# Will this change to a Trainium2 kernel pass its check?

The kernel runs 3 model parts in a row (gemma270, modernb, openelm) on the 8 cores of one Trainium2 chip. It is written with Tile and Bass and kept as a source tree under src/, which a build step joins into one file. The check builds it, runs it in the instruction-level simulator with the race detector on, and compares the outputs with a reference. The source before the change passes.

## The change

~~~diff
--- a/src/common/acttable.py
+++ b/src/common/acttable.py
@@ -20,6 +20,10 @@
         if self.used:
             after(self.core, section, *self.used)
         self.load, self.used = section, [section]
+    def switch(self, func):
+        if SETS[func.name] != self.set:
+            self.set = SETS[func.name]
+            self.core.nc.scalar.preload_act_table_set(self.set)
     def __call__(self, out, in_, func, **kw):
         self.want(func.name)
         done = self.core.nc.scalar.activation(out, in_, func, **kw)
--- a/src/common/gated.py
+++ b/src/common/gated.py
@@ -1,4 +1,4 @@
-from src.common.hw import ALU, BF16, F32, P
+from src.common.hw import ALU, BANK_F32, BF16, F32, P
 from src.common.pipe import Pipe
 LAG = 2
 class Step:
@@ -8,31 +8,38 @@
         sizes = [m for _, m in self.tiles]
         cuts = [i for i in range(len(sizes)) if i == 0 or sizes[i] != sizes[i - 1]] + [len(sizes)]
         return [(slice(a, b), sizes[a]) for a, b in zip(cuts, cuts[1:])]
+def places(pipe, banks):
+    return [(pipe.bank(b, [BANK_F32]), 0, b) for b in banks]
 class Gated:
-    def __init__(self, pipe, steps, n, banks, hid, func, source, out, r=None):
+    def __init__(self, pipe, steps, n, ring, hid, func, source, out, r=None):
         core = pipe.core
-        self.pipe, self.nc, self.steps, self.banks, self.hid, self.func = pipe, core.nc, steps, banks, hid, func
+        self.pipe, self.nc, self.steps, self.ring, self.hid, self.func = pipe, core.nc, steps, ring, hid, func
         self.source, self.out_bank, self.r, self.n = source, out[1], r, n
         most = max(len(s.tiles) for s in steps)
-        ring = [pipe.bank(b, [most * 2 * n]) for b in banks]
         pipe.adopt(out[0], [out[1]])
-        self.views = [[self.view(ring[t % len(ring)], len(s.tiles), j) for j in range(2)] for t, s in enumerate(steps)]
+        self.views = [[self.view(t, len(s.tiles), j) for j in range(2)] for t, s in enumerate(steps)]
         self.acts = [core.tmp("act", [P, most, n], BF16) for _ in range(2)]
         self.gates = [core.tmp("gate", [P, most, n], F32) for _ in range(2)] if r is not None else []
-    def view(self, bank, k, j):
-        return bank[:, 0 : k * 2 * self.n].rearrange("p (f j n) -> p f j n", f=k, j=2)[:, :, j, :]
+        self.projected = [set() for _ in steps]
+    def view(self, t, k, j):
+        tile, at, _ = self.ring[t % len(self.ring)]
+        return tile[:, at : at + k * 2 * self.n].rearrange("p (f j n) -> p f j n", f=k, j=2)[:, :, j, :]
     def bank(self, t):
-        return self.banks[t % len(self.banks)]
-    def project(self, t):
+        return self.ring[t % len(self.ring)][2]
+    def project(self, t, tiles=None):
         s, pe = self.steps[t], self.nc.tensor
+        tiles = [f for f in (range(len(s.tiles)) if tiles is None else tiles) if f not in self.projected[t]]
+        self.projected[t].update(tiles)
         def emit():
-            for f, (_, m) in enumerate(s.tiles):
+            for f in tiles:
+                m = s.tiles[f][1]
                 for j in range(2):
                     pairs = s.projections[f][j]
                     for i, (lhsT, rhs) in enumerate(pairs):
                         mm = pe.matmul(self.views[t][j][0:m, f, :], lhsT, rhs, start=i == 0, stop=i == len(pairs) - 1)
             return mm
-        self.pipe.pe(emit, reads=[self.source, *s.weights], banks=[self.bank(t)])
+        if tiles:
+            self.pipe.pe(emit, reads=[self.source, *s.weights], banks=[self.bank(t)])
     def scale(self, t):
         if self.r is not None:
             k = len(self.steps[t].tiles)
@@ -79,9 +86,9 @@
                     guests.pop(0)()
         for guest in guests:
             guest()
-def feed_forward(core, name, *args, behind=(), **how):
+def feed_forward(core, name, steps, n, banks, *args, behind=(), **how):
     pipe = Pipe(core, name)
-    gated = Gated(pipe, *args, **how)
+    gated = Gated(pipe, steps, n, places(pipe, banks), *args, **how)
     with pipe.section(gated.func, behind):
         gated.run()
     return pipe.anchors
--- a/src/gemma270/ffn.py
+++ b/src/gemma270/ffn.py
@@ -1,21 +1,26 @@
-from src.common.gated import Gated, Step
+from src.common.gated import Gated, Step, places
 from src.common.hw import ACT
 from src.common.matmul import cols
 from src.common.pipe import Pipe
 from src.gemma270.config import DIM_TILES, G_M2, HIDDEN_BANKS, HIDDEN_TILES
 from src.gemma270.project import Residual, add_normed, output_bank
 class Ffn:
-    def __init__(self, core, i, g, behind=(), guests=None):
+    def __init__(self, core, i, g):
         self.core, self.i, self.g = core, i, g
         self.bank, self.acc, self.sums = output_bank(core, g)
-        s, step = f"g{i}.", g.hidden_step
-        h, hid, r = (core.tile(s + t + g.tag) for t in ("h2", "hid", "r2"))
-        steps = [self.step(range(t, t + step), h, hid) for t in range(0, HIDDEN_TILES, step)]
-        pipe = Pipe(core, f"{s}ffn{g.tag}")
-        gated = Gated(pipe, steps, g.size, HIDDEN_BANKS, hid, ACT.Gelu_apprx_tanh, h, (self.bank, g.out_bank), r)
-        with pipe.section(gated.func, behind):
+        self.end = None
+    def gated(self, pipe, ring):
+        g, s = self.g, f"g{self.i}."
+        h, hid, r = (self.core.tile(s + t + g.tag) for t in ("h2", "hid", "r2"))
+        steps = [self.step(range(t, t + g.hidden_step), h, hid) for t in range(0, HIDDEN_TILES, g.hidden_step)]
+        return Gated(pipe, steps, g.size, ring, hid, ACT.Gelu_apprx_tanh, h, (self.bank, g.out_bank), r)
+    def section(self, guests=None):
+        pipe = Pipe(self.core, f"g{self.i}.ffn{self.g.tag}")
+        gated = self.gated(pipe, places(pipe, HIDDEN_BANKS))
+        with pipe.section(gated.func):
             gated.run(guests(pipe) if guests else ())
         self.end = pipe.anchors
+        return self
     def step(self, tiles, h, hid):
         c, s, w = tiles[0] // 4, f"g{self.i}.", self.core.stream
         gate, up, down = (w[f"{s}w_{kind}{c}"] for kind in ("gate", "up", "down"))
--- /dev/null
+++ b/src/gemma270/last.py
@@ -0,0 +1,59 @@
+from src.common.arena import view
+from src.common.hw import ACT, ALU, P
+from src.common.pipe import Pipe
+from src.gemma270.config import A, B, DIM_TILES, G_M2, GROUPS
+N = 32
+SUM_BANK = 1
+def odd(t):
+    return t[..., 0:64].rearrange("p k (i s) -> p k i s", s=2)[..., 1] if len(t.shape) == 3 else t[:, 0:64].rearrange("p (i s) -> p i s", s=2)[..., 1]
+class Last:
+    def __init__(self, core):
+        self.core, self.nc = core, core.nc
+        self.sq, self.z, self.old, self.log, self.r = (core.tile("g.last_" + t) for t in ("sq", "z", "old", "log", "r"))
+        self.ones, self.gains = core.tile("ones"), core.tile("gains")
+    def cut(self, t, g):
+        at = N * GROUPS.index(g)
+        return t[..., at : at + N]
+    def gather(self, g):
+        self.nc.gpsimd.tensor_copy(self.cut(self.old[:], g), odd(self.core.tile("g.x" + g.tag)[:]))
+    def steps(self, pipe, ffn, sums):
+        g, nc = ffn.g, self.nc
+        y, bank = odd(ffn.acc), g.out_bank
+        pipe.adopt(ffn.bank, [bank])
+        eps = self.core.tile(f"g{ffn.i}.eps2{g.tag}")
+        gain = self.core.gain_block(G_M2 + 5 * ffn.i, DIM_TILES, N)
+        sq, z, log = (self.cut(t[:], g) for t in (self.sq, self.z, self.log))
+        def add_up():
+            for k in range(DIM_TILES):
+                done = nc.tensor.matmul(sums[0], self.ones[:], sq[:, k, :], start=k == 0, stop=k == DIM_TILES - 1)
+            return done
+        return [
+            lambda: pipe.act(lambda: nc.scalar.activation(sq, y, ACT.Square), writes=[(self.sq, g.tag)], banks=[bank]),
+            lambda: pipe.pe(add_up, reads=[(self.sq, g.tag), self.ones], banks=[sums[1]]),
+            lambda: pipe.dve(lambda: nc.vector.tensor_tensor(log, sums[0], odd(eps[:]), ALU.add), reads=[eps], writes=[(self.log, g.tag)], banks=[sums[1]]),
+            lambda: pipe.dve(lambda: nc.vector.tensor_tensor(z, y, gain, ALU.mult), reads=[self.gains], writes=[(self.z, g.tag)], banks=[bank]),
+        ]
+    def guests(self, ffn):
+        sums = ffn.bank[:, DIM_TILES * A.size : DIM_TILES * A.size + N], A.out_bank
+        return lambda pipe: self.steps(pipe, ffn, sums)
+    def section(self, ffn):
+        pipe = Pipe(self.core, "g1.last")
+        tile = pipe.bank(SUM_BANK, [512])
+        square, add_up, take, scale = self.steps(pipe, ffn, (tile[:, 0:N], SUM_BANK))
+        act, v, out = self.nc.scalar, self.nc.vector, self.core.tile("m.x")
+        shape = [P, DIM_TILES, 2 * N]
+        with pipe.section(ACT.Exp):
+            square()
+            pipe.fill(tile, SUM_BANK, 1)
+            add_up()
+            take(), scale()
+            pipe.act(lambda: act.activation(self.log[:], self.log[:], ACT.Ln), reads=[self.log], writes=[self.log])
+            pipe.act(lambda: act.activation(self.r[:], self.log[:], ACT.Exp, scale=-0.5), reads=[self.log], writes=[self.r])
+            pipe.fill(tile, SUM_BANK, 4)
+            spread = self.r[:].unsqueeze(1).to_broadcast(shape)
+            pipe.dve(lambda: v.tensor_tensor(self.z[:], self.z[:], spread, ALU.mult), reads=[self.z, self.r], writes=[self.z])
+            for step, to, tiles in ((0, slice(0, 5), slice(0, 5)), (1, slice(5, 6), slice(0, 1))):
+                emit = lambda: v.tensor_tensor(out[:, to], self.old[:, tiles], self.z[:, tiles], ALU.add)
+                pipe.dve(emit, reads=[self.old, self.z], writes=[(out, step)])
+        return pipe.anchors
+
--- a/src/gemma270/plan.py
+++ b/src/gemma270/plan.py
@@ -2,21 +2,27 @@
 from src.common.hw import BF16, F32, I32
 from src.common.stream import rows_of
 from src.gemma270.config import A, DIM_TILES, GROUPS, HIDDEN_TILES, LAYERS, TOKENS
-STAGES = ["g0.front", "g0.first", "g0.attendB", "g0.ffnA", "g0.behindA", "g0.ffnB", "g1.behindB", "g1.ffnA", "g1.behindA", "g1.ffnB", "g1.postB"]
+STAGES = ["g0.front", "g0.first", "g0.attendB", "g0.ffnA", "g0.behindA", "g0.ffnB", "g1.behindB", "g1.behindA", "g1.ffnB", "g1.postB"]
 ATTEND = [("g0.first", "g0.attendB"), ("g1.behindB", "g1.behindA")]
 HOME = [("g0.first", "g0.behindA"), ("g1.behindB", "g1.behindA")]
 MADE = [("g0.front", "g0.front"), ("g0.behindA", "g1.behindB")]
+FFN = [("g0.ffnA", "g0.ffnB"), ("g1.behindA", "g1.ffnB")]
 NEXT = dict(zip(STAGES, STAGES[1:]))
 def buffers():
     n = TOKENS
     b = [
         Buf("g.x_rows", [2, 640], BF16, "load", "g0.front", parts=80),
         Buf("g.turn_rows", [2, 2, 128], BF16, "load", "g0.front", parts=80),
-        Buf("g.cos", [n], F32, "load", "g1.ffnA"),
-        Buf("g.sin", [n], F32, "load", "g1.ffnA"),
+        Buf("g.cos", [n], F32, "load", "g1.behindA"),
+        Buf("g.sin", [n], F32, "load", "g1.behindA"),
         Buf("g.key_pos", [256], I32, "load", "g0.front"),
         Buf("g.mask", [256], BF16, "load", "g1.behindA"),
         Buf("g.go", [1], F32, "load", "end"),
+        Buf("g.last_sq", [DIM_TILES, 64], BF16, "g1.ffnB", "g1.postB"),
+        Buf("g.last_z", [DIM_TILES, 64], F32, "g1.ffnB", "g1.postB"),
+        Buf("g.last_old", [DIM_TILES, 64], F32, "g1.ffnB", "g1.postB"),
+        Buf("g.last_log", [64], F32, "g1.ffnB", "g1.postB"),
+        Buf("g.last_r", [64], F32, "g1.ffnB", "g1.postB"),
         *(Buf(f"g.work_{x}Q", [512], F32, "g0.front", "g0.first") for x in "ab"),
     ]
     for g in GROUPS:
@@ -27,7 +33,7 @@
     for i in range(LAYERS):
         for k, g in enumerate(GROUPS):
             s, t, m = f"g{i}.", g.tag, g.size
-            made, att, home, ffn = MADE[i][k], ATTEND[i][k], HOME[i][k], s + "ffn" + t
+            made, att, home, ffn = MADE[i][k], ATTEND[i][k], HOME[i][k], FFN[i][k]
             b += [
                 Buf(s + "h" + t, [DIM_TILES, m], BF16, made, made),
                 Buf(s + "k" + t, [2, m], BF16, made, home),
@@ -40,7 +46,7 @@
                 Buf(s + "mix" + t, [2, 4, m], BF16, att, home),
                 Buf(s + "h2" + t, [DIM_TILES, m], BF16, home, ffn),
                 Buf(s + "r2" + t, [m], F32, home, ffn),
-                Buf(s + "eps2" + t, [m], F32, home, NEXT[ffn]),
+                Buf(s + "eps2" + t, [m], F32, home, "m.qkv" if i else NEXT[ffn]),
                 Buf(s + "hid" + t, [HIDDEN_TILES, m], BF16, ffn, NEXT[ffn]),
             ]
     return b
--- a/src/gemma270/project.py
+++ b/src/gemma270/project.py
@@ -59,27 +59,6 @@
         self.scaled(self.z)
     def add(self):
         self.pipe.dve(lambda: self.nc.vector.tensor_tensor(self.x[:], self.x[:], self.z[:], ALU.add), reads=[self.x, self.z], writes=[self.x])
-class Last(Residual):
-    def __init__(self, pipe, ffn, sums):
-        core, n, g = pipe.core, 32, ffn.g
-        odd = lambda t: t[..., 0:64].rearrange("p k (i s) -> p k i s", s=2)[..., 1] if len(t.shape) == 3 else t[:, 0:64].rearrange("p (i s) -> p i s", s=2)[:, :, 1]
-        shape = [P, DIM_TILES, n]
-        tiles = core.tmp("sq", shape, BF16), core.tmp("work_a", shape, F32), core.tmp("rstd_ln", [P, n], F32), core.tmp("rstd", [P, n], F32)
-        eps2 = core.tile(f"g{ffn.i}.eps2{g.tag}")
-        super().__init__(pipe, g, (odd(ffn.acc), g.out_bank), sums, G_M2 + 5 * ffn.i, eps2, tiles)
-        self.shape, self.n, self.old, self.eps2_odd = shape, n, odd(self.x[:]), odd(eps2[:])
-        self.sum_view = sums[0][:, sums[1] : sums[1] + n]
-        self.out = core.tile("m.x")
-    def scale(self):
-        gain = self.core.gain_block(self.first_gain, DIM_TILES, self.n)
-        self.pipe.dve(lambda: self.nc.vector.tensor_tensor(self.z[:], self.y, gain, ALU.mult), reads=[self.gains], writes=[self.z], banks=[self.bank])
-    def take(self):
-        emit = lambda: self.nc.vector.tensor_tensor(self.log[:], self.sum_view, self.eps2_odd, ALU.add)
-        self.pipe.dve(emit, reads=[self.plus], writes=[self.log], banks=[self.sum_bank])
-    def add(self):
-        for step, out, tiles in ((0, slice(0, 5), slice(0, 5)), (1, slice(5, 6), slice(0, 1))):
-            emit = lambda: self.nc.vector.tensor_tensor(self.out[:, out, 32:64], self.old[:, tiles], self.z[:, tiles, :], ALU.add)
-            self.pipe.dve(emit, reads=[self.x, self.z], writes=[(self.out, ("B", step))])
 class Output(Residual):
     def __init__(self, pipe, i, g, y, sums, tiles):
         view_of = view(y[0], DIM_TILES, g.size, start=y[1])
--- a/src/gemma270/stretches.py
+++ b/src/gemma270/stretches.py
@@ -2,7 +2,7 @@
 from src.common.pipe import Pipe
 from src.gemma270.attend import BANK_KEYS, Attention
 from src.gemma270.config import A, B, DIM_TILES
-from src.gemma270.project import Last, Output, norm_tiles
+from src.gemma270.project import Output, norm_tiles
 from src.gemma270.qkv import KeysValues, Queries
 def finish(out, before=lambda: None, between=lambda: None):
     out.square()
@@ -185,37 +185,25 @@
         kv.value()
         q.square(pipe, 0)
     return pipe.anchors, q
-def behind_a(core, i, ffn):
-    pipe = Pipe(core, f"g{i}.behindA")
+def turn_queries(core, q):
+    pipe = Pipe(core, "g1.turnB")
+    q.adopt(pipe)
+    with pipe.section():
+        for part in range(len(q.places)):
+            for step in q.turn(pipe, part):
+                step()
+def behind_a(core, ffn):
+    pipe = Pipe(core, "g1.behindA")
     wide, two = pipe.bank(0, [3 * BANK_KEYS]), pipe.bank(4, [2 * BANK_KEYS])
-    att = WideAttention(pipe, i, wide, two, ffn.bank)
-    res = ffn.residual(pipe, (two, 768, 5), norm_tiles(core, A.size))
-    out = Output(pipe, i, B, (wide, 1024, 2), (two, 800, 5), norm_tiles(core, B.size))
-    with pipe.section(ACT.Exp):
-        res.square()
-        att.run(
-            scores=lambda: (res.scale(), res.add_up()),
-            top=res.take,
-            scores3=lambda: pipe.fill(ffn.bank, 3, 3),
-            top3=res.rstd,
-            normalize3=lambda: (res.norm(), res.add()),
-        )
+    gated = ffn.gated(pipe, [(wide, 0, 0), (wide, 512, 1), (two, 0, 4)])
+    att = WideAttention(pipe, 1, wide, two, ffn.bank)
+    out = Output(pipe, 1, B, (wide, 1024, 2), (two, 800, 5), norm_tiles(core, B.size))
+    with pipe.section(ACT.Exp):
+        att.run(scores3=lambda: pipe.fill(ffn.bank, 3, 3))
         out.project()
-        finish(out, lambda: pipe.fill(two, 4, 2), lambda: pipe.fill(two, 4, 10))
-    return pipe.anchors
-def last(core, ffn):
-    pipe = Pipe(core, "g1.last")
-    sums = pipe.bank(1, [BANK_KEYS])
-    pipe.adopt(ffn.bank, [B.out_bank])
-    res = Last(pipe, ffn, (sums, 0, 1))
-    with pipe.section(ACT.Exp):
-        res.square()
-        pipe.fill(sums, 1, 1)
-        res.add_up()
-        res.scale()
-        res.take()
-        res.rstd()
-        pipe.fill(sums, 1, 4)
-        res.norm(), res.add()
-    return pipe.anchors
+        rest = lambda: (gated.project(0), gated.project(1), gated.project(2, range(2)))
+        finish(out, lambda: gated.project(0, range(2)), rest)
+        core.act.switch(gated.func)
+        gated.run()
+    ffn.end = pipe.anchors
 
--- a/src/modernb/plan.py
+++ b/src/modernb/plan.py
@@ -12,7 +12,7 @@
         Buf("m.key_pos", [512], I32, "late", "late"),
         Buf("m.gap", [512], F32, "late", "late"),
         Buf("m.mask", [512], BF16, "late", "m.att"),
-        Buf("m.x", [DIM_TILES, n], BF16, "g1.behindA", "m.att"),
+        Buf("m.x", [DIM_TILES, n], BF16, "g1.postB", "m.att"),
         Buf("m.x1", [DIM_TILES, n], F32, "m.att", "m.ffn"),
         Buf("m.xb", [DIM_TILES, n], BF16, "m.att", "m.att"),
         Buf("m.h", [DIM_TILES, n], BF16, "m.qkv", "m.qkv"),
--- a/src/modernb/qkv.py
+++ b/src/modernb/qkv.py
@@ -8,11 +8,6 @@
 PART = [P, HALF, TOKENS]
 def exchange(core):
     return Exchange(core, [core.tile("m.keys"), core.tile("m.vals")], 2)
-def take(core, engine):
-    src = core.tile("g.xA")[:].rearrange("p k (i s) -> p k i s", s=2)[:, :, :, 1]
-    dst = core.tile("m.x")[:, :, 0:32]
-    engine.tensor_copy(dst[:, 0:5, :], src)
-    engine.tensor_copy(dst[:, 5, :], src[:, 0, :])
 class Turned:
     def __init__(self, pipe, weight, scale, plain, rotated):
         core = pipe.core
@@ -48,11 +43,11 @@
     def __init__(self, core):
         self.core, self.nc = core, core.nc
         pipe = self.pipe = Pipe(core, "m.front")
-        self.banks = {b: pipe.bank(b, [512]) for b in (0, 1, 3, 4, 5, 6, 7)}
+        self.banks = {b: pipe.bank(b, [512]) for b in (0, 1, 4, 5, 6, 7)}
         place = lambda b: (self.banks[b], b)
         self.k, self.v, self.q, self.h, x = (core.tile("m." + t) for t in ("k", "v", "q", "h", "x"))
         self.norm = LayerNorm(pipe, self.h, x, x, G_A, place(6))
-        self.keys = Turned(pipe, core.stream["m.w_k"], 1.0, place(5), place(3))
+        self.keys = Turned(pipe, core.stream["m.w_k"], 1.0, place(5), place(6))
         self.queries = Turned(pipe, core.stream["m.w_q"], 0.125, place(4), place(7))
         self.a, self.b = [core.tmp("m_a", PART, F32, 2) for _ in range(2)], [core.tmp("m_b", PART, F32, 2) for _ in range(2)]
     def key(self, half):
--- a/src/schedule.py
+++ b/src/schedule.py
@@ -7,6 +7,7 @@
 from src.gemma270 import config as g_config, front as g_front, load as g_load, output as g_output, plan as g_plan, qkv as g_qkv, stretches
 from src.gemma270.config import A, B
 from src.gemma270.ffn import Ffn
+from src.gemma270.last import Last
 from src.modernb import attend as m_attend, config as m_config, ffn as m_ffn, load as m_load, plan as m_plan, qkv as m_qkv
 from src.openelm import attend as o_attend, cache as o_cache, config as o_config, ffn as o_ffn, output as o_output, plan as o_plan, project as o_project, qkv as o_qkv
 STAGES = ["load"] + g_plan.STAGES[:3] + ["late"] + g_plan.STAGES[3:]
@@ -79,34 +80,36 @@
     end = stretches.attend_b(core)
     with behind(core, *end):
         late_tables(core)
-    _, q = stretches.between(core, Ffn(core, 0, A))
+    _, q = stretches.between(core, Ffn(core, 0, A).section())
     ex = g_qkv.exchange(core, 1)
     g_qkv.send(core, 1, A, ex)
     core.stream.release("g0.w_o")
-    ffn = Ffn(core, 0, B, guests=lambda pipe: q.guests(pipe, [0]))
+    ffn = Ffn(core, 0, B).section(lambda pipe: q.guests(pipe, [0]))
     core.stream.release(*g_plan.gated_weights(0))
     return ffn, ex
 def second_layer(core, before, ex):
     _, q = stretches.behind_b(core, 1, before)
     sent = g_qkv.send(core, 1, B, ex)
     ex.close()
-    core.stream.hold(core.tile("g1.keysB"), core.tile("g1.valsB"))
     core.stream.under_way(2)
     core.stream.queue([*m_plan.weights(core.ins)[2:], *o_plan.cache(core)])
     core.stream.release("g1.w_k", "g1.w_v", "g1.w_q")
-    ffn = Ffn(core, 1, A, guests=lambda pipe: q.guests(pipe, [0, 1]))
-    stretches.behind_a(core, 1, ffn)
+    stretches.turn_queries(core, q)
+    a, b = Ffn(core, 1, A), Ffn(core, 1, B)
+    stretches.behind_a(core, a)
+    core.stream.release("g1.w_o")
+    last = Last(core)
     with behind(core, sent):
-        m_qkv.take(core, core.nc.gpsimd)
+        for g in (A, B):
+            last.gather(g)
         for name in ("m.q", "o.q"):
             core.nc.gpsimd.memset(core.tile(name)[:], 0.0)
     ex = m_qkv.exchange(core)
-    core.stream.release("g1.w_o")
-    ffn = Ffn(core, 1, B)
+    b.section(last.guests(a))
     core.stream.release(*g_plan.gated_weights(1))
-    stretches.last(core, ffn)
-    return ffn, ex
-def modernb(core, before, ex):
+    last.section(b)
+    return (a, b), ex
+def modernb(core, ffns, ex):
     weights = o_plan.weights(core.ins)
     end = m_qkv.front(core)
     m_qkv.send(core, ex)
@@ -116,7 +119,8 @@
     core.stream.hold_sent(core.tile("m.k"), core.tile("m.v"))
     core.stream.queue(weights[:5])
     with behind(core, *end):
-        before.add(warm=False)
+        for ffn in ffns:
+            ffn.add(warm=False)
         for g in (A, B):
             g_output.rows(core, g, (0, 3))
         for n in range(5):
~~~

## Review

The diff moves the second layer's group A feed-forward into behind_a, which shares banks 0, 1 and 4 with attention through a ring over the tiles wide and two, and it drops bank 3 from the modernb front. How does Pipe in src/common/pipe.py order bank and tile accesses, and what do bank, adopt and section do when one tile spans several banks?

~~~text
$ cat -n src/common/pipe.py | sed -n '1,80p'
1	from contextlib import contextmanager
2	from src.common.hw import BANK_BYTES, BANK_F32, F32, width
3	from src.common.order import after
4	PE, DVE, ACTE = "pe", "dve", "act"
5	class Pipe:
6	    def __init__(self, core, name):
7	        self.core, self.name = core, name
8	        nc = core.nc
9	        self.engines = {PE: nc.tensor, DVE: nc.vector, ACTE: nc.scalar}
10	        if core.pipe_sems is None:
11	            core.pipe_sems = {e: core.tc.alloc_semaphore(f"pipe_{e}") for e in self.engines}
12	        self.sem = core.pipe_sems
13	        self.count = dict.fromkeys(self.engines, 0)
14	        self.seen = {e: dict.fromkeys(self.engines, 0) for e in self.engines}
15	        self.knew = {}
16	        self.parts = {}
17	        self.bank_users = {}
18	        self.bank_tiles = {}
19	        self.used = {}
20	        self.anchors = []
21	    def bank(self, first, shape, dtype=F32):
22	        tile = self.core.arena.bank(first, shape, dtype)
23	        size = width(dtype)
24	        for n in shape:
25	            size *= n
26	        return self.adopt(tile, range(first, first + -(-size // BANK_BYTES)))
27	    def adopt(self, tile, banks):
28	        for b in banks:
29	            self.bank_tiles.setdefault(b, []).append(tile)
30	        return tile
31	    @contextmanager
32	    def section(self, func=None, behind=()):
33	        core, done = self.core, {}
34	        with core.tc.tile_critical(name=self.name, done=done) as section:
35	            if func is not None:
36	                core.act.enter(section, func)
37	            yield
38	            for tile, steps in self.used.values():
39	                for e, n in steps.items():
40	                    done.setdefault((self.sem[e], n), []).append(tile)
41	            for e, n in self.count.items():
42	                if n:
43	                    done.setdefault((self.sem[e], n), [])
44	        after(core, section, *behind)
45	        nc = core.nc
46	        self.anchors = [nc.tensor.nop(), nc.vector.nop(), nc.scalar.nop()]
47	        for x in self.anchors:
48	            after(core, x, section)
49	    def cells(self, item):
50	        tile, part = item if isinstance(item, tuple) else (item, None)
51	        mine = self.parts.setdefault(id(tile), {})
52	        cell = mine.setdefault(part, [None, {}])
53	        return tile, cell, list(mine.values()) if part is None else [cell] + ([mine[None]] if None in mine else [])
54	    def needs(self, e, reads, writes, banks):
55	        out = {}
56	        def want(f, n):
57	            if n > self.seen[e][f]:
58	                out[f] = max(out.get(f, 0), n)
59	        for x in reads:
60	            for writer, _ in self.cells(x)[2]:
61	                if writer and (writer[0] != e or e != PE):
62	                    want(*writer)
63	        for x in writes:
64	            for writer, readers in self.cells(x)[2]:
65	                for f, n in [*([writer] if writer else []), *readers.items()]:
66	                    if f != e or e != PE:
67	                        want(f, n)
68	        for b in banks:
69	            for f, n in self.bank_users.get(b, {}).items():
70	                if f != e:
71	                    want(f, n)
72	        covered = lambda f, n: any(g != f and self.knew[g, m].get(f, 0) >= n for g, m in out.items())
73	        return {f: n for f, n in out.items() if not covered(f, n)}
74	    def step(self, e, emit, reads=(), writes=(), banks=(), single=True):
75	        engine = self.engines[e]
76	        needs = sorted(self.needs(e, reads, writes, banks).items())
77	        for f, n in needs:
78	            for g, m in {**self.knew[f, n], f: n}.items():
79	                self.seen[e][g] = max(self.seen[e][g], m)
80	        carried = needs.pop() if needs and single and e != PE else None
~~~

Pipe orders bank users only between different engines inside one Pipe (lines 68 to 71); across sections it relies on tile_critical and on arena.bank tiles (line 22). Among the hazards opened are shared bytes of the g.last_* and m.x buffers, and banks released or reallocated while the accumulators live. How does src/common/arena.py place buffers by stage and hand out banks?

~~~text
$ cat -n src/common/arena.py | sed -n '1,80p'
1	from src.common.hw import BANK_BYTES, BANK_F32, BF16, F32, P, width
2	SBUF_BYTES = 207 * 1024
3	SCRATCH_BYTES = 30 * 1024
4	class Buf:
5	    def __init__(self, name, shape, dtype, first, last, parts=P):
6	        self.name, self.shape, self.dtype, self.first, self.last, self.parts = name, list(shape), dtype, first, last, parts
7	        size = width(dtype)
8	        for n in shape:
9	            size *= n
10	        self.bytes = -(-size // 32) * 32
11	        self.offset = None
12	def lay_out(bufs, stages):
13	    order = {s: i for i, s in enumerate(stages)}
14	    top, done = 0, []
15	    for b in sorted(bufs, key=lambda b: -b.bytes):
16	        lo, hi = order[b.first], order[b.last]
17	        assert lo <= hi, b.name
18	        near = sorted((d for d in done if order[d.first] <= hi and order[d.last] >= lo), key=lambda d: d.offset)
19	        at = 0
20	        for d in near:
21	            if at + b.bytes <= d.offset:
22	                break
23	            at = max(at, d.offset + d.bytes)
24	        b.offset = at
25	        done.append(b)
26	        top = max(top, at + b.bytes)
27	    return top
28	class Arena:
29	    def __init__(self, tc, stack, bufs, stages):
30	        self.bufs = {b.name: b for b in bufs}
31	        assert len(self.bufs) == len(bufs)
32	        self.fixed = lay_out(bufs, stages)
33	        self.ring_bytes = (SBUF_BYTES - SCRATCH_BYTES - self.fixed) // 64 * 64
34	        assert self.ring_bytes > 0
35	        self.sbuf = stack.enter_context(tc.sbuf_pool(name="arena", bufs=1))
36	        self.psum = stack.enter_context(tc.psum_pool(name="banks", bufs=1))
37	        self.at = 0
38	        self.count = 0
39	        self.tiles = {}
40	    def tile(self, name):
41	        if name not in self.tiles:
42	            b = self.bufs[name]
43	            self.tiles[name] = self.sbuf.tile([b.parts, *b.shape], b.dtype, name=f"a_{b.name}", tag=f"a_{b.name}", offset=b.offset)
44	        return self.tiles[name]
45	    def chunk(self, name, shape, dtype=BF16, parts=P):
46	        at, self.at = self.last_chunk = self.next_chunk(shape, dtype)
47	        return self.sbuf.tile([parts, *shape], dtype, name=f"w_{name}", tag=f"w_{name}", offset=self.fixed + at)
48	    def next_chunk(self, shape, dtype=BF16):
49	        size = width(dtype)
50	        for n in shape:
51	            size *= n
52	        size = -(-size // 64) * 64
53	        at = self.at if self.at + size <= self.ring_bytes else 0
54	        return at, at + size
55	    def bank(self, first, shape, dtype=F32, parts=P):
56	        size = width(dtype)
57	        for n in shape:
58	            size *= n
59	        banks = -(-size // BANK_BYTES)
60	        assert first + banks <= 8
61	        self.count += 1
62	        whole = self.psum.tile([P, banks * BANK_F32 * 4 // width(dtype)], dtype, name=f"b{first}_{self.count}", tag=f"b{first}_{self.count}", offset=first * BANK_BYTES)
63	        return whole
64	def view(tile, *dims, parts=P, start=0):
65	    n = 1
66	    for d in dims:
67	        n *= d
68	    flat = tile[0:parts, start : start + n]
69	    if len(dims) == 1:
70	        return flat
71	    names = "abcd"[: len(dims)]
72	    return flat.rearrange(f"p ({' '.join(names)}) -> p {' '.join(names)}", **dict(zip(names, dims)))
~~~

lay_out lets two Bufs share bytes when their stage spans do not meet (lines 16 to 23), and bank places a PSUM tile at first times BANK_BYTES (line 62) with no check of its own against live tiles. From the GROUPS import in plan.py and last.py: what are size, hidden_step, out_bank of A and B, and HIDDEN_BANKS, that decide which banks are shared?

~~~text
$ cat -n src/gemma270/config.py | sed -n '1,45p'
1	LAYERS = 2
2	DIM_TILES = 5
3	DIM = 640
4	HEADS = 4
5	HEAD = 256
6	HIDDEN_TILES = 16
7	EPS = 1e-6
8	TOKENS = 160
9	class Group:
10	    def __init__(self, tag, first, size, hidden_step, **banks):
11	        self.tag, self.first, self.size = tag, first, size
12	        self.cols = slice(first, first + size)
13	        self.blocks = size // 32
14	        self.first_block = first // 32
15	        self.key_tiles = size // 16
16	        self.hidden_step = hidden_step
17	        self.out_bank, self.sum_bank, self.query_banks = banks["out"], banks["sums"], banks["queries"]
18	A = Group("A", 0, 64, 4, out=3, sums=3, queries=(6,))
19	B = Group("B", 64, 96, 2, out=2, sums=1, queries=(6, 2))
20	GROUPS = (A, B)
21	HIDDEN_BANKS = (0, 1, 7)
22	KEY_BANK, VALUE_BANK = 4, 5
23	G_A, G_QN, G_KN, G_A2, G_M, G_M2 = 0, 10, 14, 18, 28, 38
24	def gain_row(ins, name, first, count):
25	    return ins[f"gemma270_{name}"].rearrange("l (k p) -> (l k) p", p=128), first, count, 1
26	def early_gains(ins):
27	    return [gain_row(ins, *x) for x in (("g_a", G_A, 10), ("g_kn", G_KN, 4), ("g_qn", G_QN, 4))]
28	def late_gains(ins):
29	    return [gain_row(ins, *x) for x in (("g_a2", G_A2, 10), ("g_m", G_M, 10), ("g_m2", G_M2, 10))]
~~~

Group A has out bank 3 and group B out bank 2 (lines 18 and 19), and behind_a takes wide over banks 0 to 2. In the diff Ffn.__init__ calls output_bank, and Ffn(core, 1, B) is now built before behind_a builds wide. What does output_bank in src/gemma270/project.py allocate and when?

~~~text
$ cat -n src/gemma270/project.py | sed -n '60,125p'
60	    def add(self):
61	        self.pipe.dve(lambda: self.nc.vector.tensor_tensor(self.x[:], self.x[:], self.z[:], ALU.add), reads=[self.x, self.z], writes=[self.x])
62	class Last(Residual):
63	    def __init__(self, pipe, ffn, sums):
64	        core, n, g = pipe.core, 32, ffn.g
65	        odd = lambda t: t[..., 0:64].rearrange("p k (i s) -> p k i s", s=2)[..., 1] if len(t.shape) == 3 else t[:, 0:64].rearrange("p (i s) -> p i s", s=2)[:, :, 1]
66	        shape = [P, DIM_TILES, n]
67	        tiles = core.tmp("sq", shape, BF16), core.tmp("work_a", shape, F32), core.tmp("rstd_ln", [P, n], F32), core.tmp("rstd", [P, n], F32)
68	        eps2 = core.tile(f"g{ffn.i}.eps2{g.tag}")
69	        super().__init__(pipe, g, (odd(ffn.acc), g.out_bank), sums, G_M2 + 5 * ffn.i, eps2, tiles)
70	        self.shape, self.n, self.old, self.eps2_odd = shape, n, odd(self.x[:]), odd(eps2[:])
71	        self.sum_view = sums[0][:, sums[1] : sums[1] + n]
72	        self.out = core.tile("m.x")
73	    def scale(self):
74	        gain = self.core.gain_block(self.first_gain, DIM_TILES, self.n)
75	        self.pipe.dve(lambda: self.nc.vector.tensor_tensor(self.z[:], self.y, gain, ALU.mult), reads=[self.gains], writes=[self.z], banks=[self.bank])
76	    def take(self):
77	        emit = lambda: self.nc.vector.tensor_tensor(self.log[:], self.sum_view, self.eps2_odd, ALU.add)
78	        self.pipe.dve(emit, reads=[self.plus], writes=[self.log], banks=[self.sum_bank])
79	    def add(self):
80	        for step, out, tiles in ((0, slice(0, 5), slice(0, 5)), (1, slice(5, 6), slice(0, 1))):
81	            emit = lambda: self.nc.vector.tensor_tensor(self.out[:, out, 32:64], self.old[:, tiles], self.z[:, tiles, :], ALU.add)
82	            self.pipe.dve(emit, reads=[self.x, self.z], writes=[(self.out, ("B", step))])
83	class Output(Residual):
84	    def __init__(self, pipe, i, g, y, sums, tiles):
85	        view_of = view(y[0], DIM_TILES, g.size, start=y[1])
86	        super().__init__(pipe, g, (view_of, y[2]), sums, G_A2 + 5 * i, None, tiles)
87	        s = f"g{i}."
88	        self.second_gain, self.weight = G_M + 5 * i, self.core.stream[s + "w_o"]
89	        self.mix, self.h, self.r2, self.eps2 = (self.core.tile(s + t + g.tag) for t in ("mix", "h2", "r2", "eps2"))
90	    def project(self, tiles=range(DIM_TILES)):
91	        def emit():
92	            for o in tiles:
93	                done = chain(self.core, self.y[:, o, :], [(self.weight[:, 2 * a + e, cols(o)], self.mix[:, e, a, :]) for a in range(4) for e in range(2)])
94	            return done
95	        self.pipe.pe(emit, reads=[self.mix, self.weight], banks=[self.bank])
96	    def add_normed(self):
97	        self.square(), self.add_up(), self.scale(), self.rstd(), self.norm(), self.add()
98	    def second(self):
99	        self.times(self.h[:], self.h, self.x[:], self.second_gain, reads=[self.x])
100	    def second_square(self):
101	        self.squares(self.x[:], reads=[self.x])
102	    def second_rstd(self):
103	        self.factors(self.r2)
104	        emit = lambda: self.nc.vector.tensor_scalar(self.eps2[:], self.sum_view, DIM * EPS, (DIM * EPS) ** 2, ALU.mult, ALU.add)
105	        self.pipe.dve(emit, writes=[self.eps2], banks=[self.sum_bank])
106	def add_normed(core, g, ps, sums, last, first_gain, plus=None, warm=True):
107	    n, x, v = g.size, core.tile("g.x" + g.tag), core.nc.vector
108	    shape = [P, DIM_TILES, n]
109	    sums = core.arena.bank(g.sum_bank, [n])[:, 0:n] if sums is None else sums
110	    core.warm.fill(last, 600 * warm)
111	    done = norms.column_sums(core, sums, norms.squares(core, ps, [DIM_TILES, n]), DIM_TILES)
112	    core.warm.fill(done, 2400 * warm)
113	    z = core.tmp("work_a", shape, F32)
114	    v.tensor_tensor(z[:], ps, core.gain_block(first_gain, DIM_TILES, n), ALU.mult)
115	    r = norms.rstd(core, sums, DIM, EPS, plus=plus)
116	    v.tensor_tensor(z[:], z[:], r[:].unsqueeze(1).to_broadcast(shape), ALU.mult)
117	    v.tensor_tensor(x[:], x[:], z[:], ALU.add)
~~~

Lines 60 to 117 did not show output_bank; they show add_normed taking arena.bank(g.sum_bank) when sums is None (line 109), which is bank 3 for A and 1 for B. Where is output_bank defined, and which other places in src/ allocate PSUM banks around the second layer and the modernb front?

~~~text
$ grep -rnE 'output_bank|\.bank\(|\.adopt\(|sums is None|\.sums\b|add_normed\(' src
src/modernb/norm.py:8:        self.sums, self.bank = [sums[0][:, TOKENS * j : TOKENS * (j + 1)] for j in range(2)], sums[1]
src/modernb/norm.py:16:                done = self.nc.tensor.matmul(self.sums[j], self.ones[:], tile[:, k, :], start=k == 0, stop=k == DIM_TILES - 1)
src/modernb/norm.py:22:        emit = lambda: self.nc.vector.scalar_tensor_tensor(self.c[:], self.sums[0].unsqueeze(1).to_broadcast(SHAPE), -1.0 / DIM, self.x[:], ALU.mult, ALU.add)
src/modernb/norm.py:31:        self.pipe.act(lambda: act.activation(self.log[:], self.sums[1], ACT.Ln, bias=self.eps), reads=[self.core.tile("eps")], writes=[self.log], banks=[self.bank])
src/modernb/output.py:6:    ps = view(core.arena.bank(6, [768], BF16), DIM_TILES, 128)
src/modernb/ffn.py:12:    bank = core.arena.bank(OUT_BANK, [DIM_TILES * TOKENS])
src/modernb/attend.py:13:        self.s = [pipe.bank(b, [512]) for b in SCORE_BANKS]
src/modernb/attend.py:14:        self.turned = [view(pipe.bank(b, [512], BF16), KEY_TILES, P) for b in TURN_BANKS]
src/modernb/attend.py:15:        self.mixed = [core.arena.bank(b, [512]) for b in MIX_BANKS]
src/modernb/attend.py:17:            pipe.adopt(tile, self.mix_halves(b - MIX_BANKS[0]))
src/modernb/load.py:11:    ps = view(core.arena.bank(3, [2 * TOKENS], BF16), 2, TOKENS)
src/modernb/qkv.py:51:        self.banks = {b: pipe.bank(b, [512]) for b in (0, 1, 3, 4, 5, 6, 7)}
src/common/warm.py:15:        zeros, out = self.operand(), self.core.arena.bank(BANK, [BANK_F32])
src/common/warm.py:20:        out = core.arena.bank(BANK, [BANK_F32]) if n else None
src/common/pipe.py:22:        tile = self.core.arena.bank(first, shape, dtype)
src/common/pipe.py:26:        return self.adopt(tile, range(first, first + -(-size // BANK_BYTES)))
src/common/gated.py:17:        ring = [pipe.bank(b, [most * 2 * n]) for b in banks]
src/common/gated.py:18:        pipe.adopt(out[0], [out[1]])
src/common/gated.py:35:        self.pipe.pe(emit, reads=[self.source, *s.weights], banks=[self.bank(t)])
src/common/gated.py:41:            self.pipe.dve(emit, reads=[self.r], writes=[gate], banks=[self.bank(t)])
src/common/gated.py:49:        self.pipe.act(emit, reads=[src] if scaled else [], writes=[act], banks=[] if scaled else [self.bank(t)], single=len(s.groups()) == 1)
src/common/gated.py:57:        self.pipe.dve(emit, reads=[act], writes=[(self.hid, t)], banks=[self.bank(t)], single=len(s.groups()) == 1)
src/common/consts.py:63:    ps = core.arena.bank(6, [n], BF16)
src/common/rope.py:11:    out = core.arena.bank(bank, [n])[:, 0:n]
src/gemma270/stretches.py:20:    y, one, two, mix = (pipe.bank(b, [BANK_KEYS]) for b in (3, 4, 5, 6))
src/gemma270/stretches.py:23:    queries.adopt(pipe)
src/gemma270/stretches.py:46:    sums, y, one, two, mix = (pipe.bank(b, [BANK_KEYS]) for b in (1, 3, 4, 5, 6))
src/gemma270/stretches.py:140:    wide, two, mix = pipe.bank(0, [3 * BANK_KEYS]), pipe.bank(4, [2 * BANK_KEYS]), pipe.bank(3, [BANK_KEYS])
src/gemma270/stretches.py:147:    kv_sums, y, key, value, res_sums, sums = (pipe.bank(b, [BANK_KEYS]) for b in (1, 2, 4, 5, 6, 7))
src/gemma270/stretches.py:190:    wide, two = pipe.bank(0, [3 * BANK_KEYS]), pipe.bank(4, [2 * BANK_KEYS])
src/gemma270/stretches.py:208:    sums = pipe.bank(1, [BANK_KEYS])
src/gemma270/stretches.py:209:    pipe.adopt(ffn.bank, [B.out_bank])
src/gemma270/output.py:11:        ps = view(core.arena.bank(banks[s], [640], BF16), DIM_TILES, 128)
src/gemma270/project.py:6:def output_bank(core, g):
src/gemma270/project.py:8:    bank = core.arena.bank(g.out_bank, [DIM_TILES * n])
src/gemma270/project.py:96:    def add_normed(self):
src/gemma270/project.py:106:def add_normed(core, g, ps, sums, last, first_gain, plus=None, warm=True):
src/gemma270/project.py:109:    sums = core.arena.bank(g.sum_bank, [n])[:, 0:n] if sums is None else sums
src/gemma270/front.py:18:        self.banks = b = [pipe.bank(i, [BANK_KEYS]) for i in range(8)]
src/gemma270/ffn.py:6:from src.gemma270.project import Residual, add_normed, output_bank
(62 lines in all)
~~~

The grep shows output_bank at project.py line 6, calling arena.bank(g.out_bank) at line 8, while behind_a takes wide over banks 0 to 2 (stretches.py line 190). The order would thus be bank 2 for B, then wide, then B's use. Does output_bank do anything more than allocate, such as a view of sums, and does anything at this point write or defer the tile?

~~~text
$ cat -n src/gemma270/project.py | sed -n '1,30p'
1	from src.common import norms
2	from src.common.arena import view
3	from src.common.hw import ACT, ALU, BF16, F32, P
4	from src.common.matmul import chain, cols
5	from src.gemma270.config import DIM, DIM_TILES, EPS, G_A2, G_M, G_M2
6	def output_bank(core, g):
7	    n = g.size
8	    bank = core.arena.bank(g.out_bank, [DIM_TILES * n])
9	    own = g.sum_bank == g.out_bank
10	    return bank, view(bank, DIM_TILES, n), bank[:, DIM_TILES * n : (DIM_TILES + 1) * n] if own else None
11	def norm_tiles(core, n):
12	    shape = [P, DIM_TILES, n]
13	    return core.tmp("sq", shape, BF16), core.tmp("work_a", shape, F32), core.tmp("rstd_ln", [P, n], F32), core.tmp("rstd", [P, n], F32)
14	class Norm:
15	    def __init__(self, pipe, g, sums, tiles):
16	        core = pipe.core
17	        self.pipe, self.core, self.nc, self.g = pipe, core, core.nc, g
18	        self.sq, self.z, self.log, self.r = tiles
19	        self.shape = [P, DIM_TILES, g.size]
20	        self.sum_view, self.sum_bank = sums[0][:, sums[1] : sums[1] + g.size], sums[2]
21	        self.gains, self.ones = core.tile("gains"), core.tile("ones")
22	    def squares(self, x, reads=(), banks=()):
23	        self.pipe.act(lambda: self.nc.scalar.activation(self.sq[:], x, ACT.Square), reads=reads, writes=[self.sq], banks=banks)
24	    def add_up(self):
25	        def emit():
26	            for k in range(DIM_TILES):
27	                done = self.nc.tensor.matmul(self.sum_view, self.ones[:], self.sq[:, k, :], start=k == 0, stop=k == DIM_TILES - 1)
28	            return done
29	        self.pipe.pe(emit, reads=[self.sq, self.ones], banks=[self.sum_bank])
30	    def times(self, out, tile, x, first_gain, reads=(), banks=()):
~~~

The outcome depends on how Tile treats a later tile whose offset overlaps an earlier one that is used afterwards. Which files and lines in lib/concourse deal with overlap, release and cycles of tiles?

~~~text
$ grep -rnE 'overlap|release.*tile|tile.*released|deadlock|Deadlock|cycle' lib/concourse
(library or docs, not printed)
~~~

Line 8 allocates B's bank at once and lines 9 to 10 only slice it, so in behind_a B's bank 2 tile precedes wide. Which pages in docs/ state how a pool tile at an explicit offset waits for, or replaces, an earlier tile on the same bytes?

~~~text
$ grep -rnE 'offset=|at an offset|fixed offset|overlapping (tile|bytes|memory)|share (the same )?(bytes|memory)|waits? for (the )?release|auto(matic(ally)?)?.?release|released (tile|when)|last use' docs
(library or docs, not printed)
~~~

The grep pointed to docs/trainium-docs/programming-models/02-tile.md, whose line 48 lets tiles placed with offset= overlap and puts the wait at a tile's first write. What exactly decides the order for B's bank 2 tile, allocated before wide but not written before it, and what happens if a tile on shared bytes is used after the other is written?

~~~text
$ cat -n docs/trainium-docs/programming-models/02-tile.md | sed -n '46,66p'
(library or docs, not printed)
~~~

The page puts the wait at a tile's first write, so B's bank 2 tile follows wide without a cycle as behind_a leaves it alone. A's accumulator in bank 3 now lives through the modernb front until ffn.add, and the front moves the rotated key from bank 3 to 6, where the norm sums lie. Does Front in src/modernb/qkv.py, from the hunk at line 51, order both uses of bank 6 and leave bank 3 otherwise untouched?

~~~text
$ cat -n src/modernb/qkv.py | sed -n '16,95p'
16	class Turned:
17	    def __init__(self, pipe, weight, scale, plain, rotated):
18	        core = pipe.core
19	        self.pipe, self.core, self.nc, self.weight, self.scale = pipe, core, core.nc, weight, scale
20	        self.h, self.turn, self.cos, self.sin = core.tile("m.h"), core.tile("turn"), core.tile("m.cos"), core.tile("m.sin")
21	        self.plain, self.rotated = plain, rotated
22	        self.raw = core.tmp("m_raw", [P, DIM_TILES, TOKENS], BF16)
23	    def view(self, place, half):
24	        n = HALF * TOKENS
25	        return place[0][:, n * half : n * half + n]
26	    def project(self, half):
27	        def emit():
28	            for o in range(HALF):
29	                out = self.view(self.plain, half).rearrange("p (k n) -> p k n", n=TOKENS)[:, o, :]
30	                done = project(self.core, out, self.weight, cols(HALF * half + o), self.h, DIM_TILES)
31	            return done
32	        self.pipe.pe(emit, reads=[self.h, self.weight], banks=[self.plain[1]])
33	    def copy(self, half):
34	        raw = self.raw[:, HALF * half : HALF * half + HALF, :].rearrange("p k n -> p (k n)")
35	        emit = lambda: self.nc.scalar.activation(raw, self.view(self.plain, half), ACT.Copy, scale=self.scale)
36	        self.pipe.act(emit, writes=[(self.raw, half)], banks=[self.plain[1]])
37	    def rotate(self, half):
38	        raw = self.raw[:, HALF * half : HALF * half + HALF, :].rearrange("p k n -> p (k n)")
39	        emit = lambda: self.nc.tensor.matmul(self.view(self.rotated, half), self.turn[:], raw, start=True, stop=True)
40	        self.pipe.pe(emit, reads=[(self.raw, half), self.turn], banks=[self.rotated[1]])
41	    def products(self, half, a, b):
42	        v, spread = self.nc.vector, lambda t: t[:].unsqueeze(1).to_broadcast(PART)
43	        raw = self.raw[:, HALF * half : HALF * half + HALF, :]
44	        self.pipe.dve(lambda: v.tensor_tensor(a[:], raw, spread(self.cos), ALU.mult), reads=[(self.raw, half), self.cos], writes=[a])
45	        x = self.view(self.rotated, half).rearrange("p (k n) -> p k n", n=TOKENS)
46	        self.pipe.dve(lambda: v.tensor_tensor(b[:], x, spread(self.sin), ALU.mult), reads=[self.sin], writes=[b], banks=[self.rotated[1]])
47	class Front:
48	    def __init__(self, core):
49	        self.core, self.nc = core, core.nc
50	        pipe = self.pipe = Pipe(core, "m.front")
51	        self.banks = {b: pipe.bank(b, [512]) for b in (0, 1, 3, 4, 5, 6, 7)}
52	        place = lambda b: (self.banks[b], b)
53	        self.k, self.v, self.q, self.h, x = (core.tile("m." + t) for t in ("k", "v", "q", "h", "x"))
54	        self.norm = LayerNorm(pipe, self.h, x, x, G_A, place(6))
55	        self.keys = Turned(pipe, core.stream["m.w_k"], 1.0, place(5), place(3))
56	        self.queries = Turned(pipe, core.stream["m.w_q"], 0.125, place(4), place(7))
57	        self.a, self.b = [core.tmp("m_a", PART, F32, 2) for _ in range(2)], [core.tmp("m_b", PART, F32, 2) for _ in range(2)]
58	    def key(self, half):
59	        a, b, k = self.a[half], self.b[half], self.k[:, HALF * half : HALF * half + HALF, :]
60	        self.keys.products(half, a, b)
61	        self.pipe.dve(lambda: self.nc.vector.tensor_tensor(k, a[:], b[:], ALU.add), reads=[a, b], writes=[(self.k, half)])
62	    def query(self, half):
63	        a, b = self.a[half], self.b[half]
64	        self.queries.products(half, a, b)
65	        def emit():
66	            for head in range(2):
67	                rows = slice(64 * head, 64 * head + 64)
68	                done = self.nc.vector.tensor_tensor(self.q[rows, HALF * half : HALF * half + HALF, head, :], a[rows], b[rows], ALU.add)
69	            return done
70	        self.pipe.dve(emit, reads=[a, b], writes=[(self.q, half)], single=False)
71	    def value(self, half):
72	        weight, bank = self.core.stream["m.w_v"], half
73	        ps, out = self.banks[bank][0:TOKENS, 0:384], slice(384 * half, 384 * half + 384)
74	        def emit():
75	            for d in range(DIM_TILES):
76	                done = self.nc.tensor.matmul(ps, self.h[:, d, :], weight[:, d, out], start=d == 0, stop=d == DIM_TILES - 1)
77	            return done
78	        self.pipe.pe(emit, reads=[self.h, weight], banks=[bank])
79	        self.pipe.act(lambda: self.nc.scalar.copy(self.v[:, out], ps), writes=[(self.v, half)], banks=[bank])
80	    def run(self):
81	        keys, queries, norm, fill = self.keys, self.queries, self.norm, lambda n: self.pipe.fill(self.banks[0], 0, n)
82	        with self.pipe.section(ACT.Exp):
83	            norm.run(fill)
84	            for half in range(2):
85	                keys.project(half)
86	                keys.copy(half)
87	            keys.rotate(0)
88	            self.key(0)
89	            queries.project(0)
90	            queries.copy(0)
91	            keys.rotate(1)
92	            self.key(1)
93	            queries.project(1)
94	            queries.copy(1)
95	            queries.rotate(0)
~~~

Front puts the norm sums and the rotated key in bank 6 through one Pipe, declares the rotated key's bank (lines 40 and 46), and its fill takes bank 0, so bank 3 is free there. The diff also drops a hold, removes stage g1.ffnA, calls att.run with one argument and adds a table switch. Which banks do warm and modernb's later stages use, and where are those names defined or still used?

~~~text
$ grep -rnE '(MIX|SCORE|TURN|OUT)_BANKS? ?=|^BANK ?=|^BANK, |g1\.ffnA|def (run|turn|adopt|guests|hold|under_way|late_tables)\(|preload_act|scale=-0\.5|warm\.fill\(|m_load\.' src
src/modernb/norm.py:32:        self.pipe.act(lambda: act.activation(self.r[:], self.log[:], ACT.Exp, scale=-0.5), reads=[self.log], writes=[self.r])
src/modernb/norm.py:37:    def run(self, fill=lambda n: None):
src/modernb/output.py:5:def turn(core):
src/modernb/project.py:22:    def run(self, fill):
src/modernb/ffn.py:7:RING, OUT_BANK = (3, 4, 5), 0
src/modernb/ffn.py:21:    core.warm.fill(end[0], 1600)
src/modernb/attend.py:7:SCORE_BANKS, TURN_BANKS, MIX_BANKS = (0, 1, 2), (3, 4), (5, 6)
src/modernb/attend.py:43:    def turn(self, a):
src/modernb/qkv.py:80:    def run(self):
src/schedule.py:45:    for name, load in (("angles", m_load.loads(core)), ("tables", consts.table_load(core)), ("mine", consts.mine_load(core))):
src/schedule.py:58:def late_tables(core):
src/schedule.py:60:    m_load.key_positions(core)
src/schedule.py:61:    m_load.to_columns(core)
src/schedule.py:62:    m_load.mask(core)
src/schedule.py:145:def run(tc, stack, ins, outs):
src/common/acttable.py:9:            self.load = self.core.nc.scalar.preload_act_table_set(self.set)
src/common/acttable.py:19:        self.core.nc.scalar.preload_act_table_set(self.set)
src/common/warm.py:3:BANK = 7
src/common/pipe.py:27:    def adopt(self, tile, banks):
src/common/gated.py:67:    def run(self, guests=()):
src/common/stream.py:16:    def under_way(self, n):
src/common/stream.py:50:    def hold(self, *tiles):
src/common/norms.py:17:    core.act(out[0:parts], log[0:parts], ACT.Exp, scale=-0.5)
src/common/norms.py:25:    core.warm.fill(last, gap)
src/gemma270/stretches.py:104:    def run(self, **others):
src/gemma270/project.py:36:        self.pipe.act(lambda: act.activation(out[:], self.log[:], ACT.Exp, scale=-0.5), reads=[self.log], writes=[out])
src/gemma270/project.py:57:        self.pipe.act(lambda: act.activation(self.r[:], self.log[:], ACT.Exp, scale=-0.5), reads=[self.log], writes=[self.r])
src/gemma270/project.py:110:    core.warm.fill(last, 600 * warm)
src/gemma270/project.py:112:    core.warm.fill(done, 2400 * warm)
src/gemma270/front.py:53:    def run(self):
src/gemma270/plan.py:5:STAGES = ["g0.front", "g0.first", "g0.attendB", "g0.ffnA", "g0.behindA", "g0.ffnB", "g1.behindB", "g1.ffnA", "g1.behindA", "g1.ffnB", "g1.postB"]
src/gemma270/plan.py:15:        Buf("g.cos", [n], F32, "load", "g1.ffnA"),
src/gemma270/plan.py:16:        Buf("g.sin", [n], F32, "load", "g1.ffnA"),
src/gemma270/attend.py:44:        self.pipe.act(lambda: nc.scalar.activation(self.rq[:], log[:], ACT.Exp, scale=-0.5), reads=[log], writes=[self.rq])
src/gemma270/attend.py:90:    def turn(self, b):
src/gemma270/qkv.py:56:        self.pipe.act(lambda: act.activation(self.r[:], self.log[:], ACT.Exp, scale=-0.5), reads=[self.log], writes=[self.r])
src/gemma270/qkv.py:57:    def turn(self):
src/gemma270/qkv.py:88:    def adopt(self, pipe):
src/gemma270/qkv.py:104:    def turn(self, pipe, j):
src/gemma270/qkv.py:128:    def guests(self, pipe, parts):
(46 lines in all)
~~~

Warm uses bank 7, and modernb attend takes banks 0 to 2, 3 to 4 and 5 to 6, thus both accumulators' banks 2 and 3; hold is at stream.py line 50 and att.run takes keyword arguments. From the modernb hunk in the diff: does the add for A and B stand before the attention in program order, and behind which anchors, so that bank 3 frees without a cycle?

~~~text
$ cat -n src/schedule.py | sed -n '76,142p'
76	    return second_layer(core, *first_layer(core, queries))
77	def first_layer(core, queries):
78	    stretches.first(core, queries)
79	    end = stretches.attend_b(core)
80	    with behind(core, *end):
81	        late_tables(core)
82	    _, q = stretches.between(core, Ffn(core, 0, A))
83	    ex = g_qkv.exchange(core, 1)
84	    g_qkv.send(core, 1, A, ex)
85	    core.stream.release("g0.w_o")
86	    ffn = Ffn(core, 0, B, guests=lambda pipe: q.guests(pipe, [0]))
87	    core.stream.release(*g_plan.gated_weights(0))
88	    return ffn, ex
89	def second_layer(core, before, ex):
90	    _, q = stretches.behind_b(core, 1, before)
91	    sent = g_qkv.send(core, 1, B, ex)
92	    ex.close()
93	    core.stream.hold(core.tile("g1.keysB"), core.tile("g1.valsB"))
94	    core.stream.under_way(2)
95	    core.stream.queue([*m_plan.weights(core.ins)[2:], *o_plan.cache(core)])
96	    core.stream.release("g1.w_k", "g1.w_v", "g1.w_q")
97	    ffn = Ffn(core, 1, A, guests=lambda pipe: q.guests(pipe, [0, 1]))
98	    stretches.behind_a(core, 1, ffn)
99	    with behind(core, sent):
100	        m_qkv.take(core, core.nc.gpsimd)
101	        for name in ("m.q", "o.q"):
102	            core.nc.gpsimd.memset(core.tile(name)[:], 0.0)
103	    ex = m_qkv.exchange(core)
104	    core.stream.release("g1.w_o")
105	    ffn = Ffn(core, 1, B)
106	    core.stream.release(*g_plan.gated_weights(1))
107	    stretches.last(core, ffn)
108	    return ffn, ex
109	def modernb(core, before, ex):
110	    weights = o_plan.weights(core.ins)
111	    end = m_qkv.front(core)
112	    m_qkv.send(core, ex)
113	    ex.close()
114	    core.stream.release("m.w_k", "m.w_v", "m.w_q")
115	    keys_values = core.tile("m.keys"), core.tile("m.vals")
116	    core.stream.hold_sent(core.tile("m.k"), core.tile("m.v"))
117	    core.stream.queue(weights[:5])
118	    with behind(core, *end):
119	        before.add(warm=False)
120	        for g in (A, B):
121	            g_output.rows(core, g, (0, 3))
122	        for n in range(5):
123	            o_cache.key_columns(core, n)
124	    core.stream.release("o.k_past")
125	    with behind(core, arrived(core, *keys_values)):
126	        g_output.send(core)
127	    m_attend.attend(core)
128	    core.stream.release("m.w_o")
129	    m_ffn.ffn(core)
130	    core.stream.release("m.w_gate", "m.w_up", "m.w_down")
131	def openelm(core):
132	    with behind(core, o_qkv.take(core)):
133	        o_cache.value_rows(core)
134	    core.stream.release("o.v_past")
135	    core.stream.hold(core.tile("o.h"))
136	    core.stream.queue(o_plan.weights(core.ins)[5:])
137	    values = o_qkv.values(core, o_qkv.qkv(core))
138	    o_qkv.place(core)
139	    for copy in values:
140	        core.nc.scalar.copy(*copy)
141	    o_attend.attend(core)
142	    o_project.project_out(core)
~~~

The add for A and B stands behind the front's anchors (schedule.py lines 111, 118 and 119) and before m_attend.attend (line 127), so both accumulators have their last use ahead of the attention's first writes in program order. The bodies of stream.hold, ActTable.enter and WideAttention.run were not read and stay open. What does the check report on the changed kernel?

## Verdict

1. The change moves A's second-layer FFN into behind_a, keeps its sum in bank 3 until after the modernb front, and computes m.x from the g.last_* tiles. 2. Bank 2: output_bank (project.py 6-10) allocates B's tile before wide covers banks 0 to 2. A tile placed with offset= waits at its first write for the last use of those written before it on the same bytes (02-tile.md line 48), and in the diff b.section is called after behind_a, so no cycle follows. 3. Bank 3: the front used it (qkv.py 51, 55). The diff moves the rotated key to bank 6, after the norm sums. Rotation follows the h that the norm makes, and its bank is declared (lines 40, 46). The add (schedule.py 119) precedes rows and the attention (127), behind the front's anchors. A's add uses its own columns of bank 3 (project.py 9-10); B's takes bank 1 (line 109). 4. Banks 0, 1 and 4 in behind_a: the projections come after out.project, which waits for mix (project.py 95), and Pipe orders banks between engines (pipe.py 68-71). 5. SBUF: lay_out separates tiles whose stages meet (arena.py 16-23); the second layer's eps2 now lasts to m.qkv, and hid follows FFN. 6. Open: the table switch against ActTable.enter, the dropped hold and ring size, and att.run's optional keywords. None shows a fault in the lines read. The heaviest risk, bank 3 kept alive, comes out ordered; the kernel likely passes.

Forecast: passes.

## The check

~~~text
tile_stack_gemma270_modernb_openelm.py: 47 modules, 2426 lines
Relative error of output 0 in the simulator: 5.278e-03
Relative error of output 1 in the simulator: 6.068e-03
Relative error of output 2 in the simulator: 6.617e-03
1 passed
~~~

## What the pass rests on

The run answered that the changed kernel passes, with relative errors of 5.278e-03 to 6.617e-03, but it did not show why. The choice on which this rests most is likely that the modernb front leaves bank 3 to A's accumulator, whose add stands behind the front's anchors. Does the kernel still build when the rotated key returns to bank 3?

Front in src/modernb/qkv.py leaves bank 3 alone, since A's accumulator lies there until ffn.add, and that add stands behind the front's anchors. With the rotated key back in bank 3, the front's first write there must wait for the last use of A's tile, the add, while the add must wait for the front to end. The kernel should fail at the build, in Tile's scheduler, with a deadlock over the bank 3 tile, before any core runs.

~~~diff
--- a/src/modernb/qkv.py
+++ b/src/modernb/qkv.py
@@ -43,11 +43,11 @@
     def __init__(self, core):
         self.core, self.nc = core, core.nc
         pipe = self.pipe = Pipe(core, "m.front")
-        self.banks = {b: pipe.bank(b, [512]) for b in (0, 1, 4, 5, 6, 7)}
+        self.banks = {b: pipe.bank(b, [512]) for b in (0, 1, 3, 4, 5, 6, 7)}
         place = lambda b: (self.banks[b], b)
         self.k, self.v, self.q, self.h, x = (core.tile("m." + t) for t in ("k", "v", "q", "h", "x"))
         self.norm = LayerNorm(pipe, self.h, x, x, G_A, place(6))
-        self.keys = Turned(pipe, core.stream["m.w_k"], 1.0, place(5), place(6))
+        self.keys = Turned(pipe, core.stream["m.w_k"], 1.0, place(5), place(3))
         self.queries = Turned(pipe, core.stream["m.w_q"], 0.125, place(4), place(7))
         self.a, self.b = [core.tmp("m_a", PART, F32, 2) for _ in range(2)], [core.tmp("m_b", PART, F32, 2) for _ in range(2)]
     def key(self, half):
~~~

Likely a deadlock at the build: Tile's scheduler should stop with the m.front section waiting for the slot of the bank 3 tile that A's add still has to read, and the add waiting for the front's anchors.

~~~text
tile_stack_gemma270_modernb_openelm.py: 47 modules, 2426 lines
E   concourse.bass_interp.DeadlockException: Deadlock detected!
E   Tile w_o.w_ox_3537 (needed by I-6247, InstRemoteWaitInc from src/common/stream.py:23) is waiting for a slot of tag 'w_o.w_ox' (without tag= or offset=, a tile's tag is its name) of pool 'arena' (bufs=1); live tiles on the bytes of that tag's free slots: w_m.w_k_1934.
E   Tile w_o.w_oy_3547 (needed by I-6252, InstRemoteWaitInc from src/common/stream.py:23) is waiting for a slot of tag 'w_o.w_oy' (without tag= or offset=, a tile's tag is its name) of pool 'arena' (bufs=1); live tiles on the bytes of that tag's free slots: w_m.w_k_1934, w_m.w_q_2302, w_m.w_v_1940.
E   Tile w_o.w_gate_4630 (needed by I-6317, InstRemoteWaitInc from src/common/stream.py:23) is waiting for a slot of tag 'w_o.w_gate' (without tag= or offset=, a tile's tag is its name) of pool 'arena' (bufs=1); live tiles on the bytes of that tag's free slots: w_m.w_o_2308, w_m.w_q_2302.
E   Tile w_o.w_up_4636 (needed by I-6322, InstRemoteWaitInc from src/common/stream.py:23) is waiting for a slot of tag 'w_o.w_up' (without tag= or offset=, a tile's tag is its name) of pool 'arena' (bufs=1); live tiles on the bytes of that tag's free slots: w_m.w_gate_2314, w_m.w_o_2308.
E   Tile b3_57_3287 (needed by I-6206, InstRemoteWaitInc from src/common/pipe.py:34) is waiting for a slot of tag 'b3_57' (without tag= or offset=, a tile's tag is its name) of pool 'banks' (bufs=1); live tiles on the bytes of that tag's free slots: b3_45_2347.
E   Tile b2_74_3984 (needed by I-6263, InstRemoteWaitInc from src/common/pipe.py:34) is waiting for a slot of tag 'b2_74' (without tag= or offset=, a tile's tag is its name) of pool 'banks' (bufs=1); live tiles on the bytes of that tag's free slots: b2_46_2348.
E   Tile a_m.hid_4237 (needed by I-6305, InstRemoteWaitInc from src/common/pipe.py:34) is waiting for a slot of tag 'a_m.hid' (without tag= or offset=, a tile's tag is its name) of pool 'arena' (bufs=1); live tiles on the bytes of that tag's free slots: a_m.keys_2910.
E   Tile w_o.w_down_4641 (needed by I-6327, InstRemoteWaitInc from src/common/stream.py:23) is waiting for a slot of tag 'w_o.w_down' (without tag= or offset=, a tile's tag is its name) of pool 'arena' (bufs=1); live tiles on the bytes of that tag's free slots: w_m.w_gate_2314, w_m.w_up_2893.
E   Tile act_5066 (needed by I-6333, InstRemoteWaitInc from src/common/pipe.py:34) is waiting for a slot of tag 'act' (without tag= or offset=, a tile's tag is its name) of pool 'scratch' (bufs=2); all of that tag's slots are held by act_4242, act_4243.
E   If the tiles on a line above must be live at the same time, raise bufs= for their tag or give some of them another tag.
E   If tiles on the same bytes must be live at the same time, give one of them other bytes, for example with offset= or a larger ring window.
Core 0 deadlocked waiting for tile slot w_o.w_ox_3537 (space=SB, bytes=1572864, tag=Some("w_o.w_ox_arena_95")) in I-6247
Core 0 deadlocked waiting for tile slot w_o.w_oy_3547 (space=SB, bytes=1572864, tag=Some("w_o.w_oy_arena_95")) in I-6252
Core 0 deadlocked waiting for tile slot w_o.w_gate_4630 (space=SB, bytes=1376256, tag=Some("w_o.w_gate_arena_95")) in I-6317
Core 0 deadlocked waiting for tile slot w_o.w_up_4636 (space=SB, bytes=1376256, tag=Some("w_o.w_up_arena_95")) in I-6322
Core 0 deadlocked waiting for tile slot b3_57_3287 (space=PSUM, bytes=262144, tag=Some("b3_57_banks_98")) in I-6206
Core 0 deadlocked waiting for tile slot b2_74_3984 (space=PSUM, bytes=262144, tag=Some("b2_74_banks_98")) in I-6263
Core 0 deadlocked waiting for tile slot a_m.hid_4237 (space=SB, bytes=147456, tag=Some("a_m.hid_arena_95")) in I-6305
Core 0 deadlocked waiting for tile slot w_o.w_down_4641 (space=SB, bytes=1572864, tag=Some("w_o.w_down_arena_95")) in I-6327
Core 0 deadlocked waiting for tile slot act_5066 (space=SB, bytes=65536, tag=Some("act_scratch_101")) in I-6333
(cores stuck: [0]; every core's waits and its program are in check.log)
1 failed
~~~

## Why

In the changed src/modernb/qkv.py, Front takes no bank 3 and puts the rotated key in bank 6. A's feed-forward accumulator stays in bank 3 until its add, which src/schedule.py places behind the front's anchors. With the rotated key back in bank 3, the build deadlocked: tile b3_57, likely Front's, waited for bytes on which b3_45, likely A's accumulator, was still live. The front then waits for the add, and the add for the front. That run bears out this one choice; the runs do not isolate the table switch, the dropped hold or the order in bank 2. In these versions the kernel passed where the front took no bank of an accumulator whose add stood behind its anchors, and failed to build where it wrote such a bank.

Read before the verdict: src/common/pipe.py:1-80, src/common/arena.py:1-80, src/gemma270/config.py:1-45, src/gemma270/project.py:60-125, src/gemma270/project.py:1-30, docs/trainium-docs/programming-models/02-tile.md:46-66, src/modernb/qkv.py:16-95, src/schedule.py:76-142.
